# Will this change to a Trainium2 kernel pass its check?

The kernel runs 3 model parts in a row (starcoder3, gmlpb, pe) on the 8 cores of one Trainium2 chip. It is written with Tile and Bass and kept as a source tree under src/, which a build step joins into one file. The check builds it, runs it in the instruction-level simulator with the race detector on, and compares the outputs with a reference. The source before the change passes.

## The change

~~~diff
--- a/src/pe/attend.py
+++ b/src/pe/attend.py
@@ -48,6 +48,12 @@
             for piece in pieces(i):
                 piece(mixed)
         yield
-    run_woven(k, "pe_att", att, banks, HEADS * TILES + 3, everything(), "pe_mix")
+    def early():
+        for name in weights.buffers:
+            k.ACT.mark(k.act.copy(m[name][:, 0:1], m["minus_half"][:, 0:1]))
+            k.DVE.mark(k.dve.tensor_copy(m[name][:, 1:2], m["minus_half"][:, 0:1]))
+        k.ACT.wait_own()
+        k.DVE.wait_own()
+    run_woven(k, "pe_att", att, banks, HEADS * TILES + 3, everything(), "pe_mix", early)
     assert COLS == HEADS and TOKENS == P * TILES
 
--- a/src/pe/layer.py
+++ b/src/pe/layer.py
@@ -81,7 +81,7 @@
             one.write()
         with section(k, "pe_mlp"):
             banks, parts = Ring([0, 1, 2, 3]), Parts(k, Ring([4, 5, 6, 7]))
-            ready = mlp.up(k, banks)
+            ready = mlp.up(k, banks, parts.banks)
             mlp.down(k, parts, ready)
             banks.over(k)
             parts.banks.over(k)
--- a/src/pe/mlp.py
+++ b/src/pe/mlp.py
@@ -1,7 +1,8 @@
 from src.common.kern import ACT
 from src.common.rows import by_tile, natural
+from src.common.setup import idle
 from src.pe.config import HALF, KT, P, QUARTER, TILES, TOKENS, UP_BLOCKS, WIDTH
-def up(k, banks):
+def up(k, banks, spare):
     m, points, used = k.mem, [], [banks.take(k.PE) for _ in range(UP_BLOCKS)]
     for half in range(2):
         for block in range(UP_BLOCKS):
@@ -11,6 +12,8 @@
                 w = m["pe_wup"][:, kt, P * block : P * block + P]
                 last = k.pe.matmul(by_tile(psum), w, moving, start=kt == 0, stop=kt == KT - 1)
             if not half:
+                if block == UP_BLOCKS - 1:
+                    idle(k, 2, spare)
                 continue
             k.ACT.wait(k.PE.mark(last))
             out, bias = m["pe_hid"][:, block, :], k.vec("pe_b_up", block)
--- a/src/starcoder3/q.py
+++ b/src/starcoder3/q.py
@@ -2,6 +2,7 @@
 from src.common.order import Ring
 from src.common.rope import Rotation
 from src.common.rows import by_tile, natural
+from src.common.setup import idle
 from src.starcoder3.config import A, B, CHUNKS, HEADS, KT, P, PIECE, PIECES, SCALE
 def bank_of(head, chunk):
     return BANKS["queries"][head + HEADS * CHUNKS.index(chunk)]
@@ -64,6 +65,7 @@
                 banks.free(self.start(head, B, point), at=head)
         order = [(0, 0), (1, 0), (2, 0)], [(0, 1), (1, 1), (2, 1)], [(0, 2), (0, 3)], [(1, 2), (1, 3)], [(2, 2), (2, 3)]
         jobs = [[lambda mixed, one=one: some(*one) for one in ones] for ones in order] + [[]]
+        jobs[0].insert(0, lambda mixed: idle(self.k, 2, banks))
         for i in (0, 3, 4, 5):
             jobs[i].insert(0, lambda mixed: self.finish())
         jobs[1].append(lambda mixed: self.keys(B))
~~~

## Review

The diff calls idle from src.common.setup, passes early to run_woven, and passes parts.banks as spare. This look starts from those names in the diff and asks where idle, run_woven, pe_att, pe_mix, minus_half and weights.buffers are defined and used across src/.

~~~text
$ grep -rnE '\bidle\b|run_woven|minus_half|weights\b|"pe_att"|"pe_mix"|early|class Ring|class Parts' src
src/starcoder3/layer.py:125:                gm_layer.late_weights(k, g)
src/starcoder3/layer.py:131:        gm_layer.late_weights(k, PIECES - 1)
src/starcoder3/kv.py:13:                weights = m[f"sc_w{'kv'[w // 2]}{kt // PIECE}"][:, kt % PIECE, P * (w % 2) : P * (w % 2) + P]
src/starcoder3/kv.py:17:                    product = k.pe.matmul(out, weights, own[:, kt % PIECE, :], start=False, stop=last)
src/starcoder3/plan.py:7:    weights(at)
src/starcoder3/plan.py:41:def weights(at):
src/starcoder3/attend.py:5:from src.common.weave import run as run_woven
src/starcoder3/attend.py:31:        weights, turned = Ring([f"sc_p{i}" for i in range(3)]), Ring([f"sc_pT{i}" for i in range(3)])
src/starcoder3/attend.py:32:        self.att, self.over = Attention(k, Ring(BANKS["scores"]), weights, turned, Ring(BANKS["turned"])), queries.over
src/starcoder3/attend.py:59:        run_woven(self.k, name, self.att, self.banks, iterations, self.it, "sc_mix", before, self.over, spare)
src/pe/layer.py:6:from src.common.setup import idle, table, warm
src/pe/layer.py:10:def early_loads(k, name, behind):
src/pe/layer.py:15:        "o": lambda: [loads.weights(k, "o")],
src/pe/layer.py:21:    k.stream.send([loads.weights(k, "down"), loads.weights(k, "up")])
src/pe/layer.py:66:            idle(k, 8, spare)
src/pe/plan.py:7:    at("pe_wo", [128, 1, WIDTH], BF16, RC + 2 * SLOT, ("gm_1", "pe_att"))
src/pe/plan.py:22:    at("pe_q", [128, TOKENS], BF16, s, ("pe_in", "pe_att"))
src/pe/plan.py:23:    at("pe_k", [128, TOKENS], BF16, s + 768, ("pe_in", "pe_att"))
src/pe/plan.py:24:    at("pe_v", [128, TILES, 128], BF16, s + 1536, ("pe_in", "pe_att"))
src/pe/plan.py:27:        at(f"pe_p{i}", [128, TOKENS], BF16, s + 7680 + 768 * i, ("pe_att", "pe_att"))
src/pe/plan.py:28:        at(f"pe_pT{i}", [128, TOKENS], BF16, s + 9984 + 768 * i, ("pe_att", "pe_att"))
src/pe/plan.py:32:    at("pe_mix", [128, TOKENS], BF16, places["mix"], ("pe_att", "pe_att"))
src/pe/plan.py:35:            at(f"pe_part{t}{j}", [128, 512], BF16, RA + 12800 + 2048 * t + 1024 * j, ("pe_att", "pe_mid"))
src/pe/loads.py:14:def weights(k, name):
src/pe/attend.py:5:from src.common.setup import idle
src/pe/attend.py:6:from src.common.weave import run as run_woven
src/pe/attend.py:26:    weights, turned = Ring([f"pe_p{i}" for i in range(3)]), Ring([f"pe_pT{i}" for i in range(3)])
src/pe/attend.py:27:    att, banks = Attention(k, Ring(BANKS["scores"]), weights, turned, Ring(BANKS["turned"])), Ring(BANKS["beside"])
src/pe/attend.py:31:        pairs = [(m["pe_mix"][:, P * t : P * t + P], m["pe_wo"][:, 0, cols])]
src/pe/attend.py:40:            others = [lambda mixed: idle(k, (5, 4, 3, 3, 2)[min(i, 4)], banks)]
src/pe/attend.py:43:        return m["pe_mix"][:, P * t : P * t + P], k.bank(OUT)[:, 0:P]
src/pe/attend.py:51:    run_woven(k, "pe_att", att, banks, HEADS * TILES + 3, everything(), "pe_mix")
src/pe/qkv.py:6:from src.common.setup import idle
src/pe/qkv.py:45:        idle(k, 4, spare)
src/common/parts.py:1:class Parts:
src/common/norm_rows.py:20:    return k.POOL.mark(k.pool.tensor_tensor(variance, variance, k.mem["minus_half"][:rows, :cols], OP.pow))
src/common/order.py:18:class Ring:
src/common/setup.py:15:    at("minus_half", [128, 8], F32, offset + 1280, ("start", "end"))
src/common/setup.py:23:        k.POOL.mark(k.pool.memset(k.mem["minus_half"][:], -0.5))
src/common/setup.py:47:        k.ACT.mark(k.act.activation(k.mem["scratch"][:, 0:1], k.mem["minus_half"][:, 0:1], function))
(56 lines in all)
~~~

The grep showed run_woven is src/common/weave.py's run, idle and minus_half lie in src/common/setup.py, and pe_p0 to pe_p2 are placed at src/pe/plan.py 27. This look asks, in setup.py, what idle takes and frees, and on which engine minus_half is written.

~~~text
$ cat -n src/common/setup.py | sed -n '1,70p'
1	from src.common import consts
2	from src.common.attention import SLOTS
3	from src.common.flip import flip
4	from src.common.kern import BF16, F32
5	from src.common.order import Ring, section
6	NAMES = (("ident", 128), ("ones", 128), ("causal", 128), ("window", 128), ("half_turn", 128), ("pair_turn", 128), ("wide", 256), ("pick", 256))
7	def place(k, offset):
8	    at = k.mem.place
9	    for name, width in NAMES:
10	        at(name, [128, width], BF16, offset, ("start", "end"))
11	        offset += 2 * width
12	    for page in range(2):
13	        at(f"vec{page}", [128, 128], F32, offset + 512 * page, ("start", "end"))
14	    at("small", [128, 64], F32, offset + 1024, ("start", "end"))
15	    at("minus_half", [128, 8], F32, offset + 1280, ("start", "end"))
16	    at("scratch", [128, 8], F32, offset + 1312, ("start", "end"))
17	    for i in range(SLOTS):
18	        at(f"att_small{i}", [128, 2], F32, offset + 1344 + 32 * i, ("start", "end"))
19	    return offset + 1344 + 32 * SLOTS
20	def identity(k):
21	    with section(k, "identity"):
22	        consts.identity(k, k.mem["ident"][:])
23	        k.POOL.mark(k.pool.memset(k.mem["minus_half"][:], -0.5))
24	def matrices(k):
25	    m = k.mem
26	    with section(k, "matrices"):
27	        k.pool.memset(m["ones"][:], 1.0)
28	        k.pool.memset(m["vec_rows1"][:], 0.0)
29	        consts.half_turn(k, m["half_turn"][:])
30	        consts.causal_mask(k, m["causal"][:])
31	        consts.window_mask(k, m["window"][:])
32	        consts.row_picker(k, m["pick"][:])
33	        consts.wide_identity(k, m["wide"][:])
34	        consts.pair_turn(k, m["pair_turn"][:])
35	def turn_vectors(k, page, bank, scaled=()):
36	    m, n = k.mem, k.vec.used[page]
37	    view, turned = flip(k, bank, [m[f"vec_rows{page}"][0:n, :]], m["ident"][:], n)
38	    k.ACT.wait(turned)
39	    point = k.ACT.mark(k.act.copy(m[f"vec{page}"][:, 0:n], view[:, 0, :]))
40	    for name, factor in scaled:
41	        k.ACT.wait_own()
42	        cols = k.vec.columns(name)
43	        point = k.ACT.mark(k.act.mul(cols, cols, factor))
44	    k.over(point, bank, f"vec{page}")
45	def table(k, function):
46	    with section(k, f"table_{function}"):
47	        k.ACT.mark(k.act.activation(k.mem["scratch"][:, 0:1], k.mem["minus_half"][:, 0:1], function))
48	def idle(k, n, banks):
49	    bank = banks.take(k.PE)
50	    for i in range(n):
51	        moving = k.mem["ident"][:, 0:1].to_broadcast([128, 512])
52	        last = k.pe.matmul(k.bank(bank), k.mem["ident"][:], moving, start=True, stop=True)
53	    banks.free(k.PE.mark(last))
54	def warm(k, n, name, bank=7):
55	    with section(k, f"warm_{name}"):
56	        banks = Ring([bank])
57	        idle(k, n, banks)
58	        banks.over(k)
~~~

The grep showed that src/pe/attend.py and src/starcoder3/attend.py import run from src/common/weave.py as run_woven, and the diff adds early as a further argument there. This look asks where run calls that argument and what stands before and after it.

~~~text
$ cat -n src/common/weave.py | sed -n '1,60p'
1	from src.common.order import section
2	from src.common.setup import idle
3	def weave(k, att, steps, heads, mixed_out, pieces, act_turns=lambda i: i % 3 == 2):
4	    mixed, n = {}, len(steps)
5	    for i in range(n + 2):
6	        work = list(pieces(i))
7	        for following in ([steps[0]] if i == 0 else []) + steps[i + 1 : i + 2]:
8	            att.begin(following)
9	        if i < n:
10	            att.middle(steps[i])
11	        for piece in work[: len(work) // 2]:
12	            piece(mixed)
13	        if 0 < i <= n:
14	            att.turn(steps[i - 1], act_turns(i))
15	        for piece in work[len(work) // 2 :]:
16	            piece(mixed)
17	        if i > 1:
18	            before = steps[i - 2]
19	            done = att.product(before)
20	            if before.last:
21	                u = (i - 2) // heads
22	                out, psum = mixed_out(u)
23	                k.ACT.wait(done)
24	                mixed[u] = att.out_credit[before.bank] = k.ACT.mark(k.act.copy(out, psum))
25	        yield i
26	    return mixed
27	def run(k, name, att, banks, iterations, it, mix, before=None, after=None, spare=0):
28	    with section(k, name):
29	        if before:
30	            before()
31	        for _ in range(iterations):
32	            next(it)
33	        if spare:
34	            idle(k, spare, banks)
35	        att.over(mix)
36	        banks.over(k)
37	        if after:
38	            after()
~~~

Weave lines 29 to 32 run early inside the section before the first step, and setup lines 48 to 53 make idle take one bank and free it at its last matmul. Following weights.buffers and att from the diff: in src/common/order.py, how do Ring and section order reuse?

~~~text
$ cat -n src/common/order.py | sed -n '1,60p'
1	from contextlib import contextmanager
2	class Line:
3	    def __init__(self, k, engine, name):
4	        self.k, self.engine, self.count = k, engine, 0
5	        self.sem = k.tc.alloc_semaphore(name)
6	    def mark(self, instruction):
7	        instruction.then_inc(self.sem, 1)
8	        self.count += 1
9	        return self, self.count, self.k.section_id
10	    def wait(self, *points):
11	        for point in points:
12	            if isinstance(point, list):
13	                self.wait(*point)
14	            elif point and point[2] == self.k.section_id:
15	                self.engine.wait_ge(point[0].sem, point[1])
16	    def wait_own(self):
17	        self.engine.wait_ge(self.sem, self.count)
18	class Ring:
19	    def __init__(self, buffers):
20	        self.buffers, self.credit, self.turn, self.at = list(buffers), [None] * len(buffers), 0, 0
21	    def take(self, writer):
22	        self.at = self.turn % len(self.buffers)
23	        self.turn += 1
24	        writer.wait(self.credit[self.at])
25	        return self.buffers[self.at]
26	    def free(self, points, at=None):
27	        self.credit[self.at if at is None else at] = points
28	    def over(self, k):
29	        for name, points in zip(self.buffers, self.credit):
30	            if points:
31	                k.over(points, name)
32	@contextmanager
33	def section(k, name):
34	    k.section_id += 1
35	    for line in k.lines:
36	        line.count = 0
37	    k.touched, k.listed, k.users, done = {}, {}, {}, {}
38	    with k.tc.tile_critical(name=name, done=done):
39	        yield
40	        unnamed = set(k.users) - {tensor[:].tensor.name for tensor in k.touched.values()}
41	        assert not unnamed, f"{unnamed} not named in the section: Tile would wait for everything"
42	        for name, tensor in k.touched.items():
43	            points = k.listed.get(name) or k.ends(tensor)
44	            for point in points:
45	                done.setdefault((point[0].sem, point[1]), []).append(tensor[:])
46	        for line in k.lines:
47	            if line.count:
48	                done.setdefault((line.sem, line.count), [])
49	    k.touched = k.listed = None
~~~

Order lines 21 to 30 and 42 to 45 answer it: a ring take waits on its own credit, and a section lists completion points per touched tensor. Following Ring credit for weights from the diff's attend.py hunk, this look asks where Attention takes, writes and frees the weights ring.

~~~text
$ grep -rnE . src/common/attention.py
1:from src.common.flip import flip
2:from src.common.softmax import exponent, scale_rows
3:SLOTS = 6
4:class Tile:
5:    def __init__(self, query, keys, masks, value, n, out, bank, last, written=lambda: None):
6:        self.query, self.keys, self.masks, self.value, self.n = query, keys, masks, value, n
7:        self.out, self.bank, self.last, self.written = out, bank, last, written
8:class Attention:
9:    def __init__(self, k, scores, weights, turned, banks):
10:        self.k, self.scores, self.weights, self.turned, self.banks = k, scores, weights, turned, banks
11:        self.count, self.out_credit, self.last = 0, {}, {}
12:        self.outs = set()
13:    def begin(self, tile):
14:        k, width, keys = self.k, 128 * tile.n, tile.keys()
15:        scores = k.bank(self.scores.take(k.PE))[:, 0:width]
16:        view = scores if len(keys.shape) == 2 else scores.rearrange("q (t c p) -> q t c p", c=8, p=16)
17:        k.PE.wait(tile.written())
18:        last = k.pe.matmul(view, tile.query(), keys, start=True, stop=not tile.masks)
19:        for i, (at, mask) in enumerate(tile.masks):
20:            cols = scores[:, 128 * at : 128 * at + 128]
21:            last = k.pe.matmul(cols, k.mem["ident"][:], k.mem[mask][:], start=False, stop=i == len(tile.masks) - 1)
22:        tile.slot, tile.small = self.count % len(self.weights.buffers), f"att_small{self.count % SLOTS}"
23:        self.count += 1
24:        top, tile.total = k.mem[tile.small][:, 0:1], lambda: k.mem[tile.small][:, 1:2]
25:        free = self.weights.credit[tile.slot]
26:        tile.exp = exponent(k, self.p(tile), scores, top, tile.total(), k.PE.mark(last), free)
27:        self.scores.free(tile.exp)
28:        self.last[self.weights.buffers[tile.slot]] = self.last[tile.small] = tile.exp
29:    def p(self, tile):
30:        return self.k.mem[self.weights.buffers[tile.slot]][:, 0 : 128 * tile.n]
31:    def middle(self, tile):
32:        tile.scaled = scale_rows(self.k, self.p(tile), tile.total(), tile.exp)
33:        self.last[self.weights.buffers[tile.slot]] = self.last[tile.small] = tile.scaled
34:    def turn(self, tile, on_act):
35:        k, p = self.k, self.p(tile)
36:        bank = self.banks.take(k.PE)
37:        k.PE.wait(tile.scaled)
38:        blocks = [p[:, 128 * j : 128 * j + 128] for j in range(tile.n)]
39:        view, turned = flip(k, bank, blocks, k.mem["ident"][:], 128)
40:        self.weights.credit[tile.slot] = self.last[self.weights.buffers[tile.slot]] = turned
(68 lines in all)
~~~

Attention lines 22 to 27 and 40 answer it: the first use of each pe_p slot has no credit, so begin hands None as free to exponent, imported from src/common/softmax.py at line 2. There, on which engines are the maximum and the exponent, and does the writer wait on the other engine's column writes?

~~~text
$ cat -n src/common/softmax.py | sed -n '1,40p'
1	from src.common.kern import ACT, AX, OP
2	def exponent(k, out, scores, top, total, ready, free):
3	    k.DVE.wait(ready)
4	    peak = k.DVE.mark(k.dve.tensor_reduce(top, scores, AX.X, OP.max, negate=True))
5	    k.ACT.wait(peak, free)
6	    return k.ACT.mark(k.act.activation(out, scores, ACT.Exp, bias=top, scale=1.0, accum_out=total))
7	def scale_rows(k, out, total, ready):
8	    k.DVE.wait(ready)
9	    k.DVE.mark(k.dve.reciprocal(total, total))
10	    k.DVE.wait_own()
11	    return k.DVE.mark(k.dve.tensor_scalar(out, out, total, None, OP.mult))
~~~

Softmax lines 3 to 5 answer it: DVE computes the maximum and ACT waits on that later DVE point before Exp, so in queue order Exp follows early's DVE wait_own. Open hazards: pe_p bytes' previous tenants, idle's bank in the q.py hunk, idle's bank in the mlp.py hunk. In src/starcoder3/q.py, which ring is banks, and what does it hold when jobs[0] runs?

~~~text
$ cat -n src/starcoder3/q.py | sed -n '6,85p'
6	def bank_of(head, chunk):
7	    return BANKS["queries"][head + HEADS * CHUNKS.index(chunk)]
8	def products(k, head, c, tiles):
9	    m, out = k.mem, by_tile(k.bank(bank_of(head, c))[:, 0 : c.size])
10	    for kt in tiles:
11	        w = m[f"sc_wq{kt // PIECE}"][:, kt % PIECE, P * head : P * head + P]
12	        moving = natural(m[f"sc_h1{c.name}{kt // PIECE}"][:, :, kt % PIECE, :], 0, c.n)
13	        product = k.pe.matmul(out, w, moving, start=kt == 0, stop=kt == KT - 1)
14	    return k.PE.mark(product)
15	class Queries:
16	    def __init__(self, k):
17	        self.k, self.raws, self.begun = k, Ring([f"sc_raw{i}" for i in range(3)]), []
18	        self.rotation = Rotation(k, "half_turn", self.raws, [f"sc_turn{i}" for i in range(4)], None)
19	        self.ready = {}
20	    def start(self, head, c, product):
21	        k, psum = self.k, self.k.bank(bank_of(head, c))[:, 0 : c.size]
22	        _, point = self.rotation.start(psum, product, k.vec("sc_b_q", head), SCALE)
23	        self.begun.append((head, c, self.raws.at, point))
24	        return point
25	    def finish(self):
26	        m, (head, c, at, point) = self.k.mem, self.begun.pop(0)
27	        out, cos, sin = m["sc_q"][:, head, c.cols], m["sc_cos"][:, c.cols], m["sc_sin"][:, c.cols]
28	        raw = m[self.raws.buffers[at]][:, 0 : c.size]
29	        self.ready[head, c] = self.rotation.finish(out, raw, point, cos, sin, at=at)
30	    def keys(self, c):
31	        m = self.k.mem
32	        raw, out, cos, sin = natural(m["sc_k_raw"][:], c.first, c.n), m["sc_kT"], m["sc_cos"], m["sc_sin"]
33	        self.ready["k", c] = self.rotation.finish(out[:, c.cols], raw, None, cos[:, c.cols], sin[:, c.cols], by_tile)
34	    def run(self, att):
35	        k = self.k
36	        self.rotation.banks = att.scores
37	        for g in range(PIECES - 1):
38	            for head in range(HEADS):
39	                products(k, head, A, range(PIECE * g, PIECE * (g + 1)))
40	        for head in range(HEADS):
41	            point = self.start(head, A, products(k, head, A, range(PIECE * (PIECES - 1), KT)))
42	            if head < 2:
43	                att.banks.free(point, at=head)
44	            else:
45	                att.out_credit[BANKS["mixed"]] = point
46	            if head:
47	                self.finish()
48	            else:
49	                self.keys(A)
50	        self.rotation.banks = att.banks
51	    def over(self):
52	        k = self.k
53	        end = (k.PE, k.PE.count, k.section_id)
54	        for name, keys in (("sc_q", False), ("sc_kT", True)):
55	            here = [point for (what, _), point in self.ready.items() if (what == "k") == keys and point[2] == k.section_id]
56	            k.over([end] + here[-1:], name)
57	        self.raws.over(k)
58	        for _, _, at, point in self.begun:
59	            k.over(point, self.raws.buffers[at])
60	    def jobs(self, banks):
61	        def some(head, n):
62	            point = products(self.k, head, B, range(PIECE * n, PIECE * (n + 1)))
63	            if n == 3:
64	                banks.free(self.start(head, B, point), at=head)
65	        order = [(0, 0), (1, 0), (2, 0)], [(0, 1), (1, 1), (2, 1)], [(0, 2), (0, 3)], [(1, 2), (1, 3)], [(2, 2), (2, 3)]
66	        jobs = [[lambda mixed, one=one: some(*one) for one in ones] for ones in order] + [[]]
67	        for i in (0, 3, 4, 5):
68	            jobs[i].insert(0, lambda mixed: self.finish())
69	        jobs[1].append(lambda mixed: self.keys(B))
70	        return jobs
~~~

Lines 62 to 68 of q.py, with the insert in the diff, give the jobs[0] order finish, idle, then the products of some, and free at=head for n == 3. The contents of the banks ring are not shown there. Following run_woven's caller in src/starcoder3/attend.py: which buffers has self.banks, and who takes from it before each head's B product is copied out?

~~~text
$ cat -n src/starcoder3/attend.py | sed -n '8,75p'
8	OUT = BANKS["mixed"]
9	SUMS = 13
10	def query_tile(k, t, head, ready):
11	    m, first, chunk = k.mem, max(0, t - WINDOW_TILES + 1), A if t < B.first else B
12	    n, bank = t - first + 1, OUT
13	    return Tile(
14	        query=lambda: m["sc_q"][:, head, P * t : P * t + P],
15	        keys=lambda: m["sc_kT"][:, P * first : P * t + P],
16	        masks=[(n - 1, "causal")] + ([(0, "window")] if n == WINDOW_TILES else []),
17	        value=lambda j: m["sc_v"][:, first + j, :],
18	        n=n,
19	        out=lambda: k.bank(bank)[:, P * head : P * head + P],
20	        bank=bank,
21	        last=head == HEADS - 1,
22	        written=lambda: [ready[head, chunk], ready["k", chunk]],
23	    )
24	def project(k, parts, t, j, ready=None):
25	    m, cols = k.mem, slice(512 * j, 512 * j + 512)
26	    pairs = [(m["sc_mix"][:, h, P * t : P * t + P], m[f"sc_wo{h}"][:, cols]) for h in range(HEADS)]
27	    parts.group(f"sc_part{t}", m[f"sc_part{t}"][:, cols], pairs, ready)
28	class Woven:
29	    def __init__(self, k, queries):
30	        self.k, self.extra = k, []
31	        weights, turned = Ring([f"sc_p{i}" for i in range(3)]), Ring([f"sc_pT{i}" for i in range(3)])
32	        self.att, self.over = Attention(k, Ring(BANKS["scores"]), weights, turned, Ring(BANKS["turned"])), queries.over
33	        self.banks = Ring(BANKS["beside"])
34	        self.parts = Parts(k, self.banks)
35	        self.queries = queries.jobs(self.banks)
36	        steps = [query_tile(k, t, head, queries.ready) for t in range(TILES) for head in range(HEADS)]
37	        self.it = weave(k, self.att, steps, HEADS, self.mixed_out, self.pieces, lambda i: i % 3 == 2 or i >= SUMS)
38	    def pieces(self, i):
39	        late = i - HEADS - 2
40	        queries = self.queries.pop(0) if self.queries else []
41	        if late < 0:
42	            return queries
43	        t, first = late // HEADS, 2 * (late % HEADS)
44	        which = range(first, first + 2)
45	        if t == 1:
46	            which = (range(3), range(3, 6), ())[late % HEADS]
47	        work = [lambda mixed, j=j: project(self.k, self.parts, t, j, mixed[t]) for j in which]
48	        if late % HEADS == 0:
49	            work = [lambda mixed: None] * len(work) + work
50	        if i < SUMS:
51	            return queries + work
52	        if i == SUMS:
53	            self.parts.evacuate_by(("act",))
54	        return work + [self.extra.pop(0) for _ in range(min(3, len(self.extra)))]
55	    def mixed_out(self, t):
56	        psum = self.k.bank(OUT)[:, 0 : P * HEADS].rearrange("q (h t) -> q h t", h=HEADS)
57	        return self.k.mem["sc_mix"][:, :, P * t : P * t + P], psum
58	    def run(self, name, iterations, before=None, spare=0):
59	        run_woven(self.k, name, self.att, self.banks, iterations, self.it, "sc_mix", before, self.over, spare)
60	def send(k, meet, t, pieces=range(COLS)):
61	    cols = slice(512 * pieces.start, 512 * pieces.stop)
62	    meet.scatter_rows((k.mem[f"sc_recv{t}"][:, cols], k.mem[f"sc_part{t}"][:, cols]))
63	assert COLS == 6
~~~

Lines 33, 35 and 39 to 47 of attend.py answer it: self.banks is Ring(BANKS beside), and project starts at i = HEADS + 2. The numbers in BANKS were not shown. Following k.over and section_id from order.py to src/common/kern.py, imported by mlp.py: what do over and bank record, and do engines wait at a section's start?

~~~text
$ cat -n src/common/kern.py | sed -n '1,80p'
1	from concourse import mybir
2	from src.common.arena import Arena
3	from src.common.order import Line
4	BF16, F32 = mybir.dt.bfloat16, mybir.dt.float32
5	OP, ACT = mybir.AluOpType, mybir.ActivationFunctionType
6	AX = mybir.AxisListType
7	CORES = 8
8	EVERYONE = [list(range(CORES))]
9	class Engine:
10	    def __init__(self, k, engine, line):
11	        self.k, self.engine, self.line = k, engine, line
12	    def __getattr__(self, name):
13	        method = getattr(self.engine, name)
14	        def call(*args, **kwargs):
15	            for operand in (*args, *kwargs.values()):
16	                if hasattr(operand, "tensor"):
17	                    self.k.users.setdefault(operand.tensor.name, set()).add(self.line)
18	            return method(*args, **kwargs)
19	        return call
20	class Kern:
21	    def __init__(self, tc, ins, outs):
22	        self.tc, self.nc, self.ins, self.outs = tc, tc.nc, ins, outs
23	        nc = tc.nc
24	        self.pid = nc.sync.partition_id()
25	        self.section_id, self.touched, self.listed, self.users = 0, None, None, {}
26	        self.mem = Arena(nc, self.touch)
27	        self.banks = [nc.alloc_psum_tensor(f"bank{i}", [128, 512], F32) for i in range(8)]
28	        engines = (("pe", nc.tensor), ("act", nc.scalar), ("dve", nc.vector), ("pool", nc.gpsimd))
29	        self.lines = [Line(self, engine, name + "_line") for name, engine in engines]
30	        self.PE, self.ACT, self.DVE, self.POOL = self.lines
31	        self.pe, self.act, self.dve, self.pool = (Engine(self, line.engine, line) for line in self.lines)
32	        self.sp = nc.sync
33	    def touch(self, name, tensor):
34	        if self.touched is not None:
35	            self.touched[name] = tensor
36	    def ends(self, tensor):
37	        lines = self.users.get(tensor[:].tensor.name, ())
38	        if not lines or any(not line.count for line in lines):
39	            lines = self.lines
40	        return [(line, line.count) for line in lines if line.count]
41	    def over(self, points, *names):
42	        points = points if isinstance(points, list) else [points]
43	        if all(point[2] == self.section_id for point in points):
44	            for name in names:
45	                self.listed[name] = points
46	    def affine(self, name, tiles):
47	        i = ("g_a", "b_a", "g_m", "b_m").index(name)
48	        return self.mem["sc_affine"][:, i, tiles.start : tiles.stop]
49	    def bank(self, i):
50	        self.touch(i, self.banks[i])
51	        return self.banks[i][:]
52	    def bank16(self, i):
53	        return self.bank(i).bitcast(BF16)
~~~

Lines 27 and 36 to 51 of kern.py show over listing a name's completion points and bank touching a PSUM tensor; the engines' wait at a section's start is not shown. Following BANKS from attend.py, pe_p from src/pe/plan.py and Ring takes: which banks are beside and queries, who takes and frees, and which tiles lie near pe_p0?

~~~text
$ grep -rnE 'BANKS = |"?(beside|queries|mixed)"?(:|=)|banks\.(take|free)\(|^    s(,| =)|at\(f?"pe_(p|q|k|v|r|t|c|s|h)|woven\.run\(|Woven\(k' src
src/starcoder3/down.py:32:    m, rows, cols, bank = k.mem, chunk.rows, slice(512 * j, 512 * j + 512), banks.take(k.PE)
src/starcoder3/down.py:38:    banks.free(point)
src/starcoder3/layer.py:49:    m, woven = k.mem, attend.Woven(k, queries)
src/starcoder3/layer.py:51:    woven.run("sc_att0", 5, lambda: queries.run(woven.att), spare=5)
src/starcoder3/layer.py:53:        woven.run("sc_att0b", 3, spare=3)
src/starcoder3/layer.py:55:        woven.run("sc_att0c", 2)
src/starcoder3/layer.py:61:        woven.run("sc_att1", 4)
src/starcoder3/layer.py:63:        woven.run("sc_att3", 2)
src/starcoder3/layer.py:66:        woven.run("sc_att4", 1)
src/starcoder3/q.py:43:                att.banks.free(point, at=head)
src/starcoder3/q.py:64:                banks.free(self.start(head, B, point), at=head)
src/starcoder3/q.py:68:            jobs[i].insert(0, lambda mixed: self.finish())
src/starcoder3/q.py:69:        jobs[1].append(lambda mixed: self.keys(B))
src/starcoder3/plan.py:70:    s = places["att"]
src/starcoder3/attend.py:49:            work = [lambda mixed: None] * len(work) + work
src/starcoder3/residual.py:11:    m, rows, cols, bank = k.mem, chunk.rows, slice(512 * j, 512 * j + 512), banks.take(k.PE)
src/starcoder3/residual.py:15:    banks.free(k.DVE.mark(k.dve.tensor_tensor(x1[:, cols], psum, x1[:, cols], OP.add)))
src/pe/owned.py:22:    m, bank, parts = k.mem, banks.take(k.PE), [k.mem[name][:] for name in received]
src/pe/owned.py:27:    banks.free(point)
src/pe/mlp.py:5:    m, points, used = k.mem, [], [banks.take(k.PE) for _ in range(UP_BLOCKS)]
src/pe/mlp.py:18:            banks.free(points[-1], at=block)
src/pe/plan.py:10:    at("pe_scales", [128, 2, WIDTH], BF16, RC + 3 * SLOT + 1024, ("pe_in", "pe_mlp"))
src/pe/plan.py:12:    at("pe_rot_raw", [128, 2, TILES, 32], BF16, RC + 2 * SLOT + 4096, ("gm_1", "pe_in"))
src/pe/plan.py:13:    at("pe_rot_wide", [128, 2, TILES, 128], BF16, RC + 2 * SLOT + 4480, ("gm_1", "pe_in"))
src/pe/plan.py:14:    at("pe_cos", [128, TOKENS], BF16, RC + 4 * SLOT, ("gm_1", "pe_in"))
src/pe/plan.py:15:    at("pe_sin", [128, TOKENS], BF16, RC + 4 * SLOT + 1024, ("gm_1", "pe_in"))
src/pe/plan.py:18:        at(f"pe_h_own{i}", [128, HALF, ROWS], BF16, places["h2own"] + 1024 + 384 * i, ("pe_in", "pe_in"))
src/pe/plan.py:19:        at(f"pe_h2_own{i}", [128, HALF, ROWS], BF16, places["h2own"] + 1792 + 384 * i, ("pe_mid", "pe_mid"))
src/pe/plan.py:20:        at(f"pe_h{i}", [128, 8, HALF, ROWS], BF16, RA + 3072 * i, ("pe_in", "pe_in"))
src/pe/plan.py:21:        at(f"pe_h2{i}", [128, 8, HALF, ROWS], BF16, RA + 6144 + 3072 * i, ("pe_in", "pe_mlp"))
src/pe/plan.py:22:    at("pe_q", [128, TOKENS], BF16, s, ("pe_in", "pe_att"))
src/pe/plan.py:23:    at("pe_k", [128, TOKENS], BF16, s + 768, ("pe_in", "pe_att"))
src/pe/plan.py:24:    at("pe_v", [128, TILES, 128], BF16, s + 1536, ("pe_in", "pe_att"))
src/pe/plan.py:26:        at(f"pe_raw{i}", [128, TOKENS], BF16, s + 7680 + 768 * i, ("pe_in", "pe_in"))
src/pe/plan.py:27:        at(f"pe_p{i}", [128, TOKENS], BF16, s + 7680 + 768 * i, ("pe_att", "pe_att"))
src/pe/plan.py:28:        at(f"pe_pT{i}", [128, TOKENS], BF16, s + 9984 + 768 * i, ("pe_att", "pe_att"))
src/pe/plan.py:31:        at(f"pe_turn{i}", [128, TOKENS], BF16, turn, ("pe_in", "pe_in"))
src/pe/plan.py:35:            at(f"pe_part{t}{j}", [128, 512], BF16, RA + 12800 + 2048 * t + 1024 * j, ("pe_att", "pe_mid"))
src/pe/plan.py:36:            at(f"pe_recv{t}{j}", [128, 512], BF16, RA + 18944 + 2048 * t + 1024 * j, ("pe_in", "pe_mid"))
src/pe/plan.py:39:    at("pe_hid", [128, UP_BLOCKS, TOKENS], BF16, places["mix"] + 768, ("pe_mlp", "pe_mlp"))
(58 lines in all)
~~~

Printed: layer.py line 51 runs five iterations with spare=5, so idle takes the shared ring again after jobs 0 to 4; pe_p lies on pe_raw at plan lines 26 and 27. Bank numbers were not shown. In src/common, where are BANKS set, and how do Parts and Rotation take and free ring banks?

~~~text
$ grep -rnE 'BANKS|beside|queries|\.take\(|\.free\(|def group|def start|def finish|tile_critical' src/common
src/common/flip.py:22:    rows, bank = own.shape[-1], banks.take(k.PE)
src/common/flip.py:28:    banks.free(read)
src/common/parts.py:9:    def group(self, name, out, pairs, ready=None):
src/common/parts.py:11:        bank = self.banks.take(k.PE)
src/common/parts.py:22:        self.banks.free(done)
src/common/arena.py:5:BANKS = {
src/common/arena.py:9:    "beside": (5, 6, 7),
src/common/arena.py:11:    "queries": (2, 3, 4, 5, 6, 7),
src/common/stream.py:8:        with self.k.tc.tile_critical(name=f"{self.name}_hold{self.turn}", done=done):
src/common/stream.py:16:        with self.k.tc.tile_critical(name=f"{self.name}_{self.turn}", done=done):
src/common/order.py:38:    with k.tc.tile_critical(name=name, done=done):
src/common/setup.py:49:    bank = banks.take(k.PE)
src/common/setup.py:53:    banks.free(k.PE.mark(last))
src/common/rope.py:5:    def start(self, psum, ready, bias, scale):
src/common/rope.py:7:        raw = k.mem[self.raws.take(k.ACT)][:, 0 : psum.shape[-1]]
src/common/rope.py:10:    def finish(self, out, raw, ready, cos, sin, view=lambda ap: ap, at=None):
src/common/rope.py:12:        bank = k.bank(self.banks.take(k.PE))[:, 0:n]
src/common/rope.py:22:        self.banks.free(free)
src/common/rope.py:25:            self.raws.free([turned, free], at)
src/common/attention.py:15:        scores = k.bank(self.scores.take(k.PE))[:, 0:width]
src/common/attention.py:27:        self.scores.free(tile.exp)
src/common/attention.py:36:        bank = self.banks.take(k.PE)
src/common/attention.py:42:        tile.turned = self.turned.take(line)
src/common/attention.py:46:        self.banks.free(tile.ready)
~~~

Lines 9 and 11 of arena.py put beside on banks 5, 6, 7 and queries on 2 to 7; parts.py lines 11 and 22 and rope.py lines 12 and 22 show the takes and frees. Still open: early writes pe_p at once over pe_raw's bytes. Following tile_critical from order.py line 38: do the docs say what its engines wait for before the first instruction?

~~~text
$ grep -rnE 'tile_critical|[Cc]ritical section|critical' docs
(library or docs, not printed)
~~~

The docs grep pointed to programming-models/02-tile.md lines 118 and 135: Tile puts no waits of its own between the instructions of a section's body, and the wait of the engines at the entry is that of a section without done=; what a section with done= waits for was not shown, so that point stays open. On the lines read, does the changed kernel pass, with Exp ordered after early and idle on banks with no live data?

## Verdict

1. early makes ACT write column 0 and DVE column 1 of each pe_p tile. attention.py lines 25 and 26 give the first Exp of each slot no credit, so its order against DVE is the main risk.
2. DVE waits for its own three marks before any later reduction. softmax.py lines 3 to 5 mark the maximum on DVE, and ACT waits for that mark before Exp. Exp thus follows DVE's column 1 write and, by ACT's own wait in early, ACT's column 0 write; it covers both columns. The waits meet increments already queued ahead on the same engine, so they close no cycle.
3. pe_p lies on pe_raw's bytes (plan.py lines 26 and 27), and line 26 marks pe_raw with pe_in. The entry wait in the docs is for a section without done=; the form with done= was not read, so this stays open, likely covered.
4. In q.py, idle takes beside[0], bank 5 (arena.py lines 9 and 11), before head 0's B product, which PE issues later in queue order. By iteration five of sc_att0 heads 0, 1 and 2 have freed their banks (q.py lines 64 and 65). The closing idle now takes bank 6 and waits for head 1's copy through Ring.take. Project starts at i = 5.
5. In pe_mlp, up holds banks 0 to 3 and idle uses bank 4 of 4 to 7, freed by its mark. Parts takes and frees in turn (parts.py lines 11 and 22), so the shift is likely harmless; mlp.down was not read.
6. Likely outcome: passes.

Forecast: passes.

## The check

~~~text
tile_stack_starcoder3_gmlpb_pe.py: 50 modules, 2057 lines
Relative error of output 0 in the simulator: 5.286e-03
Relative error of output 1 in the simulator: 7.751e-03
Relative error of output 2 in the simulator: 8.249e-03
1 passed
~~~

## What the pass rests on

The changed kernel passed with errors of 5.286e-03 to 8.249e-03. Early's column 1 write is ordered before Exp because the same DVE later marks the maximum that ACT waits for. To test that engine choice: which copies and marks does POOL already issue in src/, and does any section wait tie POOL to Exp?

~~~text
$ grep -rnE 'k\.POOL|k\.pool\.|"pool"' src
src/starcoder3/residual.py:9:    k.pool.dma_start(out=x1[:], in_=row.to_broadcast([chunk.rows, WIDTH]), accum_op=OP.add, max_dma_last_dim=3072)
src/schedule.py:16:    k.sends = Stream(k, "pool", k.pool, 0)
src/common/kern.py:28:        engines = (("pe", nc.tensor), ("act", nc.scalar), ("dve", nc.vector), ("pool", nc.gpsimd))
src/common/norm_rows.py:19:    k.POOL.wait(k.DVE.mark(k.dve.tensor_scalar(variance, variance, eps, None, OP.add)))
src/common/norm_rows.py:20:    return k.POOL.mark(k.pool.tensor_tensor(variance, variance, k.mem["minus_half"][:rows, :cols], OP.pow))
src/common/setup.py:23:        k.POOL.mark(k.pool.memset(k.mem["minus_half"][:], -0.5))
src/common/setup.py:27:        k.pool.memset(m["ones"][:], 1.0)
src/common/setup.py:28:        k.pool.memset(m["vec_rows1"][:], 0.0)
src/common/consts.py:4:    k.POOL.mark(k.pool.memset(out, value))
src/common/consts.py:5:    k.POOL.wait_own()
src/common/consts.py:6:    k.POOL.mark(k.pool.affine_select(out, out, pattern, op, fill, base=base, channel_multiplier=step))
src/common/consts.py:24:    k.POOL.mark(k.pool.memset(out, 0.0))
src/common/consts.py:27:        k.POOL.wait_own()
src/common/consts.py:28:        k.POOL.mark(k.pool.affine_select(middle, middle, [[-1, 16]], OP.not_equal, 1.0, base=-16 * c, channel_multiplier=1))
src/gmlpb/positions.py:11:            k.POOL.mark(k.pool.tensor_copy(out, raw.rearrange("q (t c p) -> q c t p", t=TILES, p=16)))
~~~

The break is to land in src/pe/attend.py, where the diff adds early before run_woven. This look asks how early's lines read in the changed file and whether another piece of this section makes POOL or DVE work that would order the column writes.

~~~text
$ cat -n src/pe/attend.py | sed -n '1,62p'
1	from src.common.arena import BANKS
2	from src.common.attention import Attention, Tile
3	from src.common.order import Ring
4	from src.common.parts import Parts
5	from src.common.setup import idle
6	from src.common.weave import run as run_woven
7	from src.common.weave import weave
8	from src.pe.config import COLS, DIM, HEADS, P, TILES, TOKENS
9	from src.pe.owned import scale
10	OUT = BANKS["mixed"]
11	EXTRA = 7
12	def query_tile(k, t, head):
13	    m, dims, bank = k.mem, slice(DIM * head, DIM * head + DIM), OUT
14	    return Tile(
15	        query=lambda: m["pe_q"][dims, P * t : P * t + P],
16	        keys=lambda: m["pe_k"][dims, :],
17	        masks=[],
18	        value=lambda j: m["pe_v"][:, j, dims],
19	        n=TILES,
20	        out=lambda: k.bank(bank)[dims, 0:P],
21	        bank=bank,
22	        last=head == HEADS - 1,
23	    )
24	def run(k, extra):
25	    m = k.mem
26	    weights, turned = Ring([f"pe_p{i}" for i in range(3)]), Ring([f"pe_pT{i}" for i in range(3)])
27	    att, banks = Attention(k, Ring(BANKS["scores"]), weights, turned, Ring(BANKS["turned"])), Ring(BANKS["beside"])
28	    parts, scaled = Parts(k, banks), []
29	    def project(t, j, mixed):
30	        cols = slice(512 * j, 512 * j + 512)
31	        pairs = [(m["pe_mix"][:, P * t : P * t + P], m["pe_wo"][:, 0, cols])]
32	        parts.group(f"pe_part{t}{j}", m[f"pe_part{t}{j}"][:], pairs, [[mixed[t], scaled]])
33	    def pieces(i):
34	        if i == 2:
35	            scaled.append(scale(k, 0))
36	        t, one = divmod(i - HEADS - 2, HEADS)
37	        if i >= EXTRA and extra:
38	            others = [lambda mixed, one=extra.pop(0): one(banks)]
39	        else:
40	            others = [lambda mixed: idle(k, (5, 4, 3, 3, 2)[min(i, 4)], banks)]
41	        return ([lambda mixed: project(t, one, mixed)] if 0 <= t < TILES else []) + others
42	    def mixed_out(t):
43	        return m["pe_mix"][:, P * t : P * t + P], k.bank(OUT)[:, 0:P]
44	    def everything():
45	        steps = [query_tile(k, t, head) for t in range(TILES) for head in range(HEADS)]
46	        mixed = yield from weave(k, att, steps, HEADS, mixed_out, pieces)
47	        for i in range(len(steps) + 2, HEADS * (TILES + 1) + 2):
48	            for piece in pieces(i):
49	                piece(mixed)
50	        yield
51	    def early():
52	        for name in weights.buffers:
53	            k.ACT.mark(k.act.copy(m[name][:, 0:1], m["minus_half"][:, 0:1]))
54	            k.DVE.mark(k.dve.tensor_copy(m[name][:, 1:2], m["minus_half"][:, 0:1]))
55	        k.ACT.wait_own()
56	        k.DVE.wait_own()
57	    run_woven(k, "pe_att", att, banks, HEADS * TILES + 3, everything(), "pe_mix", early)
58	    assert COLS == HEADS and TOKENS == P * TILES
~~~

Lines 51 to 57 of attend.py show early on ACT and DVE alone, and positions.py line 11 shows POOL issuing tensor_copy. No POOL mark is waited for by ACT in attention.py lines 13 to 28 or softmax.py lines 2 to 6. Does moving the column 1 writes to POOL, with POOL's own wait, leave them unordered with Exp?

The choice of DVE for the column 1 writes orders them before Exp. DVE issues its maximum after those writes and its own wait, and ACT waits for the maximum's mark before Exp overwrites the same bytes. The ring credit is None on each slot's first use and gives nothing. With POOL as the writer, its mark and own wait hold only POOL, so nothing in softmax.py lines 3 to 6 orders the POOL writes against Exp, and the race detector should report a write-write race on pe_p0.

~~~diff
--- a/src/pe/attend.py
+++ b/src/pe/attend.py
@@ -51,9 +51,9 @@
     def early():
         for name in weights.buffers:
             k.ACT.mark(k.act.copy(m[name][:, 0:1], m["minus_half"][:, 0:1]))
-            k.DVE.mark(k.dve.tensor_copy(m[name][:, 1:2], m["minus_half"][:, 0:1]))
+            k.POOL.mark(k.pool.tensor_copy(m[name][:, 1:2], m["minus_half"][:, 0:1]))
         k.ACT.wait_own()
-        k.DVE.wait_own()
+        k.POOL.wait_own()
     run_woven(k, "pe_att", att, banks, HEADS * TILES + 3, everything(), "pe_mix", early)
     assert COLS == HEADS and TOKENS == P * TILES
 
~~~

Likely a data race: the simulator should raise a RaceCondition between a POOL tensor_copy at line 54 of src/pe/attend.py and the ACT Exp at line 6 of src/common/softmax.py, on a pe_p tile, likely pe_p0.

~~~text
tile_stack_starcoder3_gmlpb_pe.py: 50 modules, 2057 lines
E   concourse.bass_interp.WorkerRaceCondition: Worker process crashed during simulation: 2 (exit code 1), 3 (exit code 1), 4 (exit code 1), 5 (exit code 1), 6 (exit code 1), 7 (exit code 1), 8 (exit code 1)
E   Worker 2 raised bass_rust.RaceCondition: Single-core race (core 1)
E   WRITE(timed_kernel/pe_p0_339) without proper synchronization with prior op WRITE(timed_kernel/pe_p0_339) which is Pool instruction #59, but this WRITE is only synchronized with Pool instructions through #58.
E   Prior Instruction I-6964 :  PL TensorCopy wait:S[collective_4_88]>=112 out=[dt.bfloat16@timed_kernel/pe_p0_339_set+1:[[384, 128], [1, 1]]] in=[dt.float32@timed_kernel/minus_half_107_set:[[8, 128], [1, 1]]]  update:S[pool_line]++1 layer=timed_kernel
E   Current Instruction I-6975 : ACT Activation wait:S[dve_line]>=270 out=[dt.bfloat16@timed_kernel/pe_p0_339_set:[[384, 128], [1, 384]], dt.float32@timed_kernel/att_small0_109_set+1:[[2, 128], [1, 1]]] in=[dt.float32@bank0_set:[[512, 128], [1, 384]], dt.float32@timed_kernel/att_small0_109_set:[[2, 128], [1, 1]], 1, 0] func=ActivationFunctionType.Exp  update:S[act_line]++1 layer=timed_kernel
E   Prior WRITE AP: PhysicalAccessPattern(ap=[[384, 128], [1, 1]], offset=1, dtype=dt.bfloat16, dynamic_ap_info=None, memref='timed_kernel/pe_p0_339', memsetref='timed_kernel/pe_p0_339_set', shape_register=None, bass_ap=None)
E   Current WRITE AP: PhysicalAccessPattern(ap=[[384, 128], [1, 384]], offset=0, dtype=dt.bfloat16, dynamic_ap_info=None, memref='timed_kernel/pe_p0_339', memsetref='timed_kernel/pe_p0_339_set', shape_register=None, bass_ap=None)
E   Shadow view of prior WRITE:2026
E   Shadow view of current WRITE:2011
E   Prior Instruction Traceback:
E     File "test_sim_stack_starcoder3_gmlpb_pe.py", line 1161, in test_tile_stack_starcoder3_gmlpb_pe
E       _rtest()
E     File "test_sim_stack_starcoder3_gmlpb_pe.py", line 867, in test_tile_stack_starcoder3_gmlpb_pe
E       _ret = tile_stack_starcoder3_gmlpb_pe_kernel(tc, ins, outs)
E     File "src/main.py:7, in tile_stack_starcoder3_gmlpb_pe_kernel
E       schedule__run(common_kern__Kern(tc, ins, outs))
E     File "src/schedule.py:18, in schedule__run
E       schedule__program(k)
E     File "src/schedule.py:29, in schedule__program
E       pe_layer__run(k)
E     File "src/pe/layer.py:56, in pe_layer__run
E       pe_attend__run(k, k.rest.pieces(3))
E     File "src/pe/attend.py:57, in pe_attend__run
E       common_weave__run(k, "pe_att", att, banks, pe_config__HEADS * pe_config__TILES + 3, everything(), "pe_mix", early)
E     File "src/common/weave.py:30, in common_weave__run
E       before()
E     File "src/pe/attend.py:54, in early
E       k.POOL.mark(k.pool.tensor_copy(m[name][:, 1:2], m["minus_half"][:, 0:1]))
E     File "src/common/kern.py:18, in call
E       return method(*args, **kwargs)
E   Current Instruction Traceback:
E     File "test_sim_stack_starcoder3_gmlpb_pe.py", line 1161, in test_tile_stack_starcoder3_gmlpb_pe
E       _rtest()
E     File "test_sim_stack_starcoder3_gmlpb_pe.py", line 867, in test_tile_stack_starcoder3_gmlpb_pe
E       _ret = tile_stack_starcoder3_gmlpb_pe_kernel(tc, ins, outs)
E     File "src/main.py:7, in tile_stack_starcoder3_gmlpb_pe_kernel
E       schedule__run(common_kern__Kern(tc, ins, outs))
E     File "src/schedule.py:18, in schedule__run
E       schedule__program(k)
E     File "src/schedule.py:29, in schedule__program
...
E     File "src/common/kern.py:18, in call
E       return method(*args, **kwargs)
E   caused by RuntimeError: in instruction I-6975: OpDebugInfo(OpDebugInfoData { op_name: None, tensorizer_id: None, filename: Some("tile_stack_starcoder3_gmlpb_pe.py"), lineno: Some(117), bass_funcname: Some("common_kern__Engine.__getattr__.<locals>.call"), kernel_name: Some("test_tile_stack_starcoder3_gmlpb_pe:timed_kernel"), 
E   (The other workers' errors are in this exception's `raised`, and on stderr.)
1 failed
~~~

## Why

In src/pe/attend.py, the change's early writes column 1 of each pe_p tile on DVE, and each slot's first Exp has no ring credit to wait for. In src/common/softmax.py, DVE marks the maximum after those writes, and ACT waits for that mark on dve_line before Exp overwrites the column; this version passed. With the writes and their own wait moved to POOL, the run ended in a RaceCondition on pe_p0 between POOL's TensorCopy and ACT's Exp, which waited on dve_line. That run does not separate DVE's own wait from the count on dve_line, and no run isolates the idle calls in q.py and mlp.py. In these runs, ACT's wait on dve_line before Exp held for pe_p writes that DVE had made ahead of the maximum, and failed for one made by POOL.

Read before the verdict: src/common/setup.py:1-70, src/common/weave.py:1-60, src/common/order.py:1-60, src/common/softmax.py:1-40, src/starcoder3/q.py:6-85, src/starcoder3/attend.py:8-75, src/common/kern.py:1-80.
